# Will this change to a Trainium2 kernel pass its check?

The kernel runs 3 model parts in a row (vitl, musicgen, llama1b) on the 8 cores of one Trainium2 chip. It is written with Tile and Bass and kept as a source tree under src/, which a build step joins into one file. The check builds it, runs it in the instruction-level simulator with the race detector on, and compares the outputs with a reference. The source before the change passes.

## The change

~~~diff
--- a/src/schedule.py
+++ b/src/schedule.py
@@ -89,10 +89,9 @@
     fold.products(k, "vitl_fold", [vitl_mlp.products(v)], 3)
     consts.fill(k, 4, 2, v.wo[:, 0:512])
     vitl_attn.divide(k, v, 1)
-    vitl_attn.turn(k, v, 1, (0,))
     own[0].sums()
     k.stream.some(3, "load_w1", behind=[first.recv[1]], depth=3)
-    vitl_attn.turn(k, v, 1, (1,))
+    vitl_attn.turn(k, v, 1)
     own[0].scales()
     fold.biases(k, "vitl_fold_out", [vitl_mlp.products(v)], 3)
     vitl_mlp.prepare(k, v)
@@ -125,9 +124,9 @@
     out[0].open()
     mg_prepare.source_flip(k, m)
     mg_prepare.scale(k, m, "wk", "g_a", range(4))
-    mg_prepare.source(k, m)
     consts.fill(k, 3, 3, v.wo[:, 0:512])
     out[0].sums()
+    mg_prepare.source(k, m)
     k.stream.some(4, "load_w2", behind=[first.recv[1]], depth=3)
     consts.fill(k, 2, 3, v.wo[:, 0:512])
     out[0].scales()
@@ -195,8 +194,8 @@
     x.scatter_half(first)
     mg_attn.peaks(k, m, 1)
     cross[0].open()
+    cross[0].sums()
     fold.products(k, "mg_fold_m", mg_prepare.products(m, "mlp"), 3)
-    cross[0].sums()
     k.stream.some(4, "load_w4", behind=[first.recv[1]], depth=3)
     cross[0].scales()
     fold.biases(k, "mg_fold_m_out", mg_prepare.products(m, "mlp"), 3)
~~~

## Review

The diff moves three things in src/schedule.py: vitl_attn.turn for tile 0 past own[0].sums, mg_prepare.source past out[0].sums, and cross[0].sums ahead of fold.products. Which calls stand before and after the moved turn, and where do own, out and first come from?

~~~text
$ cat -n src/schedule.py | sed -n '50,129p'
50	    vitl_enter.load(k, v)
51	    k.first.load(k.nc.scalar)
52	    v.cols.load(k.nc.scalar)
53	    vitl_enter.load_biases(k, v)
54	    consts.build(k)
55	    mine, theirs, last = v.loads(), m.loads(), l.loads()
56	    k.stream.plan([*mine, *theirs[:9]])
57	    for both in (last[0:2], last[2:4]):
58	        k.stream.by_turns(both)
59	    k.stream.plan([*theirs[9:], *last[4:]])
60	    k.stream.some(3, "load_first")
61	    k.gains.load(k.nc.sync)
62	    consts.preload(k, F.Exp)
63	    vitl_enter.scales(k, v)
64	    k.first.spread(7)
65	    for w in k.half:
66	        vitl_enter.leave(k, v, w.h)
67	        x.normed(w)
68	    llama_merge.diagonals(k, l)
69	    consts.rest(k)
70	    v.cols.spread(6)
71	    consts.fill(k, 7, 1, v.wk[:, 0:4, :])
72	    vitl_enter.heads(k, v, 0)
73	    k.stream.some(12, "load_entry", behind=[second.hT])
74	    vitl_enter.heads(k, v, 1)
75	def vitl(k, v, m, l, merging):
76	    x, (first, second) = k.x, k.half
77	    own = [vitl_own.attention(k, v, h) for h in (0, 1)]
78	    out = [vitl_own.result(k, v, h) for h in (0, 1)]
79	    vitl_attn.peaks(k, v, 0)
80	    consts.fill(k, 8, 4, v.wk[:, 0:4, :])
81	    vitl_attn.divide(k, v, 0)
82	    vitl_attn.turn(k, v, 0)
83	    vitl_attn.weigh(k, v, 0)
84	    vitl_attn.project(k, v, 0)
85	    x.scatter_half(first)
86	    vitl_attn.peaks(k, v, 1)
87	    own[0].open()
88	    k.gains.spread(3)
89	    fold.products(k, "vitl_fold", [vitl_mlp.products(v)], 3)
90	    consts.fill(k, 4, 2, v.wo[:, 0:512])
91	    vitl_attn.divide(k, v, 1)
92	    vitl_attn.turn(k, v, 1, (0,))
93	    own[0].sums()
94	    k.stream.some(3, "load_w1", behind=[first.recv[1]], depth=3)
95	    vitl_attn.turn(k, v, 1, (1,))
96	    own[0].scales()
97	    fold.biases(k, "vitl_fold_out", [vitl_mlp.products(v)], 3)
98	    vitl_mlp.prepare(k, v)
99	    vitl_attn.weigh(k, v, 1)
100	    own[0].normalize()
101	    own[0].leave()
102	    x.normed(first)
103	    vitl_attn.project(k, v, 1)
104	    x.scatter_half(second)
105	    own[0].low()
106	    vitl_mlp.scale(k, v)
107	    consts.preload(k, F.Sigmoid)
108	    fold.products(k, "mg_fold", mg_prepare.products(m, "attn"), 3)
109	    fold.biases(k, "mg_fold_out", mg_prepare.products(m, "attn"), 3)
110	    own[1].open()
111	    consts.fill(k, 8, 2, v.wo[:, 0:512])
112	    vitl_mlp.up(k, v, 0)
113	    k.stream.some(7, "load_c2", behind=[first.hT])
114	    own[1].sums()
115	    vitl_mlp.down(k, v, 0, (0,))
116	    mg_prepare.scale(k, m, "wq", "g_a", range(4))
117	    vitl_mlp.down(k, v, 0, (1,))
118	    x.scatter_half(first)
119	    own[1].scales()
120	    own[1].normalize()
121	    own[1].leave()
122	    x.normed(second)
123	    mg_prepare.scale(k, m, "wq", "g_a", range(4, 8))
124	    own[1].low()
125	    out[0].open()
126	    mg_prepare.source_flip(k, m)
127	    mg_prepare.scale(k, m, "wk", "g_a", range(4))
128	    mg_prepare.source(k, m)
129	    consts.fill(k, 3, 3, v.wo[:, 0:512])
~~~

The first hunk changes lines 92-95: turn for index 0 now follows own[0].sums and the load_w1 stream; own and out come from vitl_own at lines 77-78, first from k.half at line 76. Where are sums, turn, source, open, scales and products defined?

~~~text
$ grep -rnE 'def (sums|turn|source|source_flip|open|scales|products|biases|attention|result|divide|weigh|some|peaks|slot|fill)\b' src
src/vitl/mlp.py:6:def products(p):
src/vitl/attn.py:7:def peaks(k, p, h, tiles=BOTH):
src/vitl/attn.py:9:def divide(k, p, h, tiles=BOTH):
src/vitl/attn.py:11:def turn(k, p, h, tiles=BOTH):
src/vitl/attn.py:13:def weigh(k, p, h, tiles=BOTH):
src/vitl/enter.py:14:def scales(k, p):
src/vitl/own.py:4:def attention(k, p, h):
src/vitl/own.py:6:def result(k, p, h):
src/musicgen/cross.py:16:def peaks(k, p, h, tiles=BOTH):
src/musicgen/cross.py:18:def divide(k, p, h, tiles=BOTH):
src/musicgen/cross.py:20:def turn(k, p, h, tiles=BOTH):
src/musicgen/cross.py:22:def weigh(k, p, h, tiles=BOTH):
src/musicgen/attn.py:13:def peaks(k, p, h, tiles=BOTH):
src/musicgen/attn.py:15:def divide(k, p, h, tiles=BOTH):
src/musicgen/attn.py:17:def turn(k, p, h, tiles=BOTH):
src/musicgen/attn.py:19:def weigh(k, p, h, tiles=BOTH):
src/musicgen/own.py:2:def attention(k, h, rows):
src/musicgen/own.py:6:def result(k, h):
src/musicgen/prepare.py:4:def source_flip(k, p):
src/musicgen/prepare.py:14:def source(k, p):
src/musicgen/prepare.py:25:def products(p, name):
src/common/mix.py:3:def turn(k, name, w, values, tiles=(0, 1)):
src/common/mix.py:63:def products(k, s, w, t, pairs):
src/common/owner.py:11:    def open(self):
src/common/owner.py:20:    def sums(self):
src/common/owner.py:42:    def scales(self):
src/common/stream.py:13:    def some(self, n, name, behind=(), depth=DEPTH):
src/common/consts.py:87:def fill(k, n, bank, rows=None):
src/common/fold.py:2:def products(k, name, parts, bank):
src/common/fold.py:13:def biases(k, name, parts, bank):
src/common/softmax.py:14:def peaks(k, name, w, keys, causal=False, tiles=(0, 1)):
src/common/softmax.py:32:def divide(k, name, w, keys, tiles=(0, 1)):
src/llama1b/merge.py:26:    def some(self, n, half):
~~~

The definitions are listed: open, sums and scales are in src/common/owner.py at lines 11, 20 and 42, the moved sums among them. Which PSUM banks, semaphores and engines does sums use, and what do scales and open do around it?

~~~text
$ cat -n src/common/owner.py | sed -n '1,80p'
1	from src.common.ops import A, F, QUAD, quarter
2	COLS = slice(0, 256)
3	def both(k, w):
4	    return [(k.consts.ident[:], w.top[:]), (k.consts.ident[:], w.low[:])]
5	class Own:
6	    def __init__(self, k, name, w, parts, out, norm=True):
7	        self.k, self.name, self.w, self.parts, self.out, self.norm = k, name, w, parts, out, norm
8	        self.bank, self.side = (k.banks.of(w.h, 0, i) for i in (0, 1))
9	    def section(self, step):
10	        return self.k.section(f"{self.name}_{step}")
11	    def open(self):
12	        k, c = self.k, self.k.consts
13	        with self.section("open") as s:
14	            for i, (lhsT, rows) in enumerate(self.parts):
15	                ins = k.nc.tensor.matmul(self.bank[:, COLS], lhsT=lhsT, rhs=rows, start=i == 0, stop=False)
16	            if self.norm:
17	                ins = k.nc.tensor.matmul(self.side[:, 0:2], lhsT=c.unit[:], rhs=c.eps[:, 0:2], start=True, stop=False)
18	            s.pe(ins)
19	            s.until(s.pe, self.bank, *k.tensors_of(*(x for pair in self.parts for x in pair)), *([self.side, c.unit, c.eps] if self.norm else []))
20	    def sums(self):
21	        k, nc, w, m, bank = self.k, self.k.nc, self.w, self.w.moments, self.bank
22	        with self.section("sums") as s:
23	            for t in (0, 1):
24	                for q in range(4):
25	                    ins = nc.tensor.matmul(bank[QUAD * q : QUAD * q + QUAD, COLS], lhsT=k.consts.sel[:, t, :], rhs=w.recv[t][:, quarter(q)],
26	                                           start=False, stop=t == 1)
27	            free = s.pe.sem, s.pe(ins)
28	            if self.norm:
29	                dve = s.dve
30	                nc.vector.wait_ge(*free)
31	                n = dve(nc.vector.bn_stats(out=m.raw[:, 0, :], in_=bank[:, COLS]))
32	                free = dve.sem, n
33	                nc.vector.wait_ge(dve.sem, n)
34	                n = dve(nc.vector.bn_aggr(out=m.mv[:], in_=m.raw[:, 0, :]))
35	                nc.vector.wait_ge(dve.sem, n)
36	                dve(nc.vector.scalar_tensor_tensor(out=m.mv[:, 1:2], in0=m.mv[:, 0:1], scalar=m.mv[:, 0:1], in1=m.mv[:, 1:2], op0=A.mult, op1=A.add))
37	                s.until(dve, m.raw, m.mv)
38	            nc.scalar.wait_ge(*free)
39	            s.act(nc.scalar.activation(out=self.out[:], in_=bank[:, COLS], func=F.Copy))
40	            s.until(s.act, self.out, bank)
41	            s.until(s.pe, *w.recv, k.consts.sel)
42	    def scales(self):
43	        k, nc, m, side = self.k, self.k.nc, self.w.moments, self.side
44	        with self.section("scales") as s:
45	            p = s.pe(nc.tensor.matmul(side[:, 0:2], lhsT=k.consts.avg[:], rhs=m.mv[:], start=False, stop=True))
46	            nc.vector.wait_ge(s.pe.sem, p)
47	            n = s.dve(nc.vector.tensor_copy(out=m.rs[:, 0:2], in_=side[:, 0:2]))
48	            nc.vector.wait_ge(s.dve.sem, n)
49	            s.dve(nc.vector.tensor_copy(out=m.mean[:], in_=m.rs[:, 0:1]))
50	            s.ends(s.dve, m.mean)
51	            n = s.dve(nc.vector.scalar_tensor_tensor(out=m.rs[:, 2:3], in0=m.rs[:, 0:1], scalar=m.rs[:, 0:1], in1=m.rs[:, 1:2],
52	                                                     op0=A.mult, op1=A.subtract, reverse1=True))
53	            nc.gpsimd.wait_ge(s.dve.sem, n)
54	            s.pool(nc.gpsimd.tensor_tensor(out=m.rs[:, 3:4], in0=m.rs[:, 2:3], in1=k.consts.power[:], op=A.pow))
55	            s.until(s.pe, m.mv, k.consts.avg)
56	            s.until(s.dve, side)
57	            s.until(s.pool, m.rs, k.consts.power)
58	    def normalize(self):
59	        nc, w, m = self.k.nc, self.w, self.w.moments
60	        with self.section("norm") as s:
61	            n = s.dve(nc.vector.tensor_scalar(out=w.centred[:], in0=self.bank[:, COLS], scalar1=m.mean[:], scalar2=None, op0=A.subtract))
62	            nc.vector.wait_ge(s.dve.sem, n)
63	            s.dve(nc.vector.tensor_scalar(out=w.yn[:], in0=w.centred[:], scalar1=m.rs[:, 3:4], scalar2=None, op0=A.mult))
64	            s.until(s.dve, w.yn, w.centred, m.mean, m.rs, self.bank)
65	    def leave(self):
66	        spread(self.k, f"{self.name}_leave", self.w, self.w.yn, self.k.consts.comp, self.w.yT)
67	    def low(self):
68	        w = self.w
69	        with self.section("low") as s:
70	            s.dve(self.k.nc.vector.tensor_tensor(out=w.low[:], in0=self.bank[:, COLS], in1=self.out[:], op=A.subtract))
71	            s.until(s.dve, w.low, self.out, self.bank)
72	def spread(k, name, w, rows, sel, out):
73	    nc, side = k.nc, k.banks.of(w.h, 0, 1)
74	    n = sel.shape[1]
75	    with k.section(name) as s:
76	        for e in (0, 1):
77	            ins = nc.tensor.matmul(side[:, 128 + n * e : 128 + n * e + n], lhsT=rows[:, e::2], rhs=sel[:], start=True, stop=True)
78	        nc.vector.wait_ge(s.pe.sem, s.pe(ins))
79	        s.dve(nc.vector.tensor_copy(out=out[:].rearrange("p (q e i) -> p e q i", q=4, e=2),
80	                                    in_=side[:, 128 : 128 + 2 * n].rearrange("p (e q i) -> p e q i", q=4, e=2)))
~~~

sums accumulates into self.bank from w.recv with tensor, then reads the bank with vector and scalar, writing self.out at line 39, and Own takes out as an argument at line 6. src/vitl/own.py is in the grep's list: which parts and out tiles do attention and result pass to Own?

~~~text
$ cat -n src/vitl/own.py | sed -n '1,20p'
1	from src.common.owner import Own, both
2	def bias(k, row):
3	    return k.consts.bias[:], row[:]
4	def attention(k, p, h):
5	    return Own(k, f"vitl_own{h}", k.half[h], [(k.consts.perm[:], p.xown[h][:]), bias(k, p.b_o)], k.half[h].top)
6	def result(k, p, h):
7	    return Own(k, f"vitl_out{h}", k.half[h], [*both(k, k.half[h]), bias(k, p.b_down)], p.y[h])
~~~

The definitions list put source at line 14 of src/musicgen/prepare.py and source_flip at line 4, and of the two only source changes its order relative to out[0].sums in the second hunk. Which tiles, banks and engines do source, source_flip and products read and write?

~~~text
$ cat -n src/musicgen/prepare.py | sed -n '1,50p'
1	from src.common.banks import b16
2	from src.common import fold
3	from src.common.ops import F, group
4	def source_flip(k, p):
5	    nc, bank = k.nc, k.banks[2]
6	    with k.section("mg_source_flip") as s:
7	        b = b16(bank)
8	        for j in range(6):
9	            ins = nc.tensor.transpose(b[:, 128 * j : 128 * j + 128], p.mem[:, j::6], k.consts.ident[:])
10	        nc.scalar.wait_ge(s.pe.sem, s.pe(ins))
11	        s.act(nc.scalar.activation(out=p.memT[:].rearrange("p j t -> p (j t)"), in_=b[:, 0:768], func=F.Copy))
12	        s.until(s.pe, p.mem, k.consts.ident)
13	        s.until(s.act, p.memT, bank)
14	def source(k, p):
15	    nc, bank = k.nc, k.banks[2]
16	    with k.section("mg_source") as s:
17	        group(k, s, bank[:, 0:128], [(p.ck[:, j, :], p.memT[:, j, :]) for j in range(6)])
18	        n = group(k, s, bank[:, 128:256], [(p.memT[:, j, :], p.cv[:, j, :]) for j in range(6)])
19	        nc.vector.wait_ge(s.pe.sem, n)
20	        s.dve(nc.vector.tensor_copy(out=p.kT[:], in_=bank[:, 0:128]))
21	        s.dve(nc.vector.tensor_copy(out=p.v[:], in_=bank[:, 128:256]))
22	        s.dve(nc.vector.memset(p.zero[:], 0.0))
23	        s.until(s.pe, p.memT, p.ck, p.cv)
24	        s.until(s.dve, p.kT, p.v, p.zero, bank)
25	def products(p, name):
26	    return {"attn": [([p.wq, p.wk, p.wv], "b_a", p.bias, None)], "cross": [([p.cq], "b_c", p.cbias, None)], "mlp": [([p.up], "b_m", p.ubias, None)]}[name]
27	def scale(k, p, name, gain, tiles=range(8)):
28	    fold.scale(k, f"mg_scale_{name}", [getattr(p, name)], gain, tiles)
~~~

result at line 7 passes p.y[h] as out, so out[0].sums writes v.y[0]; source reads memT, ck, cv and bank 2 and writes kT, v and zero. A hazard opens if y[0] shares bytes with these tiles, as source now runs after that write. Where does src place y, ck, cv, memT, kT, mem and zero?

~~~text
$ grep -rnE '\b(y|ck|cv|memT|kT|mem|zero)\b *(=|\[|,|\()|"(y|ck|cv|memT|kT|mem|zero|vitl_y[^"]*)"|arena' src
src/vitl/attn.py:4:    return lambda t: [(k.half[i].kT, 192) for i in (0, 1)]
src/vitl/plan.py:7:        a, ins = k.arena, k.ins
src/vitl/plan.py:14:        self.y = [a.place("vitl_y", f"vitl_y{h}", [128, 256], BF16) for h in (0, 1)]
src/vitl/own.py:7:    return Own(k, f"vitl_out{h}", k.half[h], [*both(k, k.half[h]), bias(k, p.b_down)], p.y[h])
src/musicgen/cross.py:13:    return lambda t: [(p.kT, SOURCE)]
src/musicgen/cross.py:23:    mix.mix(k, "mg_cross", k.half[h], sources(p), p.zero[:], tiles=tiles)
src/musicgen/attn.py:9:    before = [(k.half[0].kT, 192)] if h else []
src/musicgen/attn.py:10:    return lambda t: before + [(k.half[h].kT, 96 * t + 96)]
src/musicgen/plan.py:5:        a, ins = k.arena, k.ins
src/musicgen/plan.py:8:        self.ck, self.cv = (a.place(f"mg_{n}", f"mg_{n}", [128, 6, 128], BF16) for n in ("ck", "cv"))
src/musicgen/plan.py:12:        self.mem = a.place("vitl_entry", "mem", [128, 768], BF16)
src/musicgen/plan.py:13:        self.memT = a.place("vitl_entry", "memT", [128, 6, 128], BF16)
src/musicgen/plan.py:14:        self.kT = a.place("heads", "mem_kT", [128, 128], BF16)
src/musicgen/plan.py:19:        self.zero = a.place("const", "mg_zero", [128, 1], F32)
src/musicgen/plan.py:25:        return [(self.mem, i["mem"][:, :]), (self.ck, source("w_ck")), (self.cv, source("w_cv")),
src/musicgen/prepare.py:9:            ins = nc.tensor.transpose(b[:, 128 * j : 128 * j + 128], p.mem[:, j::6], k.consts.ident[:])
src/musicgen/prepare.py:11:        s.act(nc.scalar.activation(out=p.memT[:].rearrange("p j t -> p (j t)"), in_=b[:, 0:768], func=F.Copy))
src/musicgen/prepare.py:12:        s.until(s.pe, p.mem, k.consts.ident)
src/musicgen/prepare.py:13:        s.until(s.act, p.memT, bank)
src/musicgen/prepare.py:17:        group(k, s, bank[:, 0:128], [(p.ck[:, j, :], p.memT[:, j, :]) for j in range(6)])
src/musicgen/prepare.py:18:        n = group(k, s, bank[:, 128:256], [(p.memT[:, j, :], p.cv[:, j, :]) for j in range(6)])
src/musicgen/prepare.py:20:        s.dve(nc.vector.tensor_copy(out=p.kT[:], in_=bank[:, 0:128]))
src/musicgen/prepare.py:22:        s.dve(nc.vector.memset(p.zero[:], 0.0))
src/musicgen/prepare.py:23:        s.until(s.pe, p.memT, p.ck, p.cv)
src/musicgen/prepare.py:24:        s.until(s.dve, p.kT, p.v, p.zero, bank)
src/schedule.py:148:    own = [mg_own.attention(k, h, v.y[h]) for h in (0, 1)]
src/schedule.py:154:    seen = x.gather_rows(6, v.y[0], first.rows, 24, hold=True)
src/schedule.py:270:    seen = x.gather_rows(7, v.y[1], second.rows, 24, hold=True)
src/schedule.py:281:    x.gather_rows(4, l.y, l.all, 12)
src/common/norm.py:4:        self.raw = k.arena.place(region, f"{name}_raw", [128, n, 6], F32)
src/common/norm.py:5:        self.mv = k.arena.place(region, f"{name}_mv", [128, 2 * n], F32)
src/common/norm.py:6:        self.rs = k.arena.place(region, f"{name}_rs", [128, 4 * n], F32)
src/common/norm.py:7:        self.mean = k.arena.place(region, f"{name}_mean", [128, 1], F32)
src/common/arena.py:34:PLAN["vitl_y"] = PLAN["mg_ck"]
src/common/work.py:5:        place, self.h = k.arena.place, h
src/common/work.py:12:        self.kT = place("heads", f"kT{h}", [128, HALF], BF16)
src/common/core.py:2:from src.common.arena import Arena
src/common/core.py:37:        self.arena, self.banks = Arena(tc.nc), Banks(tc.nc)
src/common/project.py:10:        s.dve(nc.vector.tensor_scalar(out=w.kT[:], in0=bank[:, 192:384], scalar1=bk, scalar2=None, op0=A.add))
src/common/project.py:19:            s.until(s.dve, w.hT, w.qT, w.kT, biases, k.banks.of(w.h, 0, 1))
(56 lines in all)
~~~

Line 34 of src/common/arena.py sets region vitl_y equal to region mg_ck, so y[0], y[1] and ck likely share bytes; memT and mem lie in vitl_entry, kT in heads, zero in const. At what offsets are these regions, and do any of them overlap?

~~~text
$ cat -n src/common/arena.py | sed -n '1,75p'
1	from src.common.ops import BF16, F32
2	SIZE = {BF16: 2, F32: 4}
3	BASE, END = 16512, 229344
4	KB = 1024
5	WEIGHTS = {
6	    "vitl_wq": 2 * KB, "vitl_wk": 2 * KB, "vitl_wv": 2 * KB, "vitl_wo": 2 * KB,
7	    "vitl_up": 8 * KB, "vitl_down": 8 * KB,
8	    "mg_wq": 2 * KB, "mg_wk": 2 * KB, "mg_wv": 2 * KB, "mg_wo": 2 * KB,
9	    "mg_cq": 2 * KB, "mg_ck": 1536, "mg_cv": 1536, "mg_co": 2 * KB,
10	    "mg_up": 8 * KB, "mg_down": 8 * KB,
11	    "llama_gate": 32 * KB, "llama_up": 32 * KB, "llama_down": 32 * KB,
12	}
13	WORK = {
14	    "all": 2 * 4 * KB,
15	    "hT": 2 * 3 * KB,
16	    "send": 4 * 2 * KB,
17	    "recv": 4 * 2 * KB,
18	    "probs": 4 * 1536,
19	    "flipT": 4 * 1536,
20	    "heads": 3840,
21	    "own": 2 * 2 * KB,
22	    "const": 7 * KB,
23	}
24	def _ends(start, sizes):
25	    out = {}
26	    for name, size in sizes.items():
27	        out[name] = (start, start + size)
28	        start += size
29	    return out, start
30	PLAN, _w = _ends(0, WEIGHTS)
31	_work, _top = _ends(_w, WORK)
32	PLAN |= _work
33	PLAN["vitl_entry"] = PLAN["llama_down"]
34	PLAN["vitl_y"] = PLAN["mg_ck"]
35	PLAN["vitl_rows"] = (PLAN["vitl_wq"][0], PLAN["vitl_wo"][1])
36	PLAN["mg_rows"] = (PLAN["mg_wq"][0], PLAN["mg_wo"][1])
37	PLAN["llama_hid"] = (PLAN["vitl_up"][0], PLAN["vitl_down"][1])
38	assert BASE + _top <= END, BASE + _top - END
39	class Arena:
40	    def __init__(self, nc):
41	        self.nc, self.used = nc, {}
42	    def place(self, region, name, shape, dtype, at=None):
43	        lo, hi = PLAN[region]
44	        size = SIZE[dtype]
45	        for n in shape[1:]:
46	            size *= n
47	        if at is None:
48	            at = self.used.get(region, 0)
49	            self.used[region] = at + (size + 31) // 32 * 32
50	        assert lo + at + size <= hi, (region, name, at, size, hi - lo)
51	        return self.nc.alloc_sbuf_tensor_at(name, list(shape), dtype, offset=BASE + lo + at)
~~~

Both regions start at one offset and place counts used per region name (lines 48-49), so y[0], 256 BF16 or 512 bytes, lies on the first 512 bytes of ck, 6 times 128 BF16 or 1536 bytes. Where are section, until, ends and tensors_of defined?

~~~text
$ grep -rnE 'def (until|ends|section|tensors_of|pe|act|dve|dma|_?sem|__call__|__enter__|__exit__|of|at|by|load|plan|release|wait\w*)\b|^class |tile_(critical|release|wait|set)|add_(dep|instruction|alloc)\w*|track|dep_tracking' src/common
src/common/norm.py:2:class Moments:
src/common/owner.py:5:class Own:
src/common/owner.py:9:    def section(self, step):
src/common/arena.py:39:class Arena:
src/common/work.py:3:class Half:
src/common/core.py:6:class Count:
src/common/core.py:9:    def __call__(self, ins, by=1):
src/common/core.py:13:class Section:
src/common/core.py:19:    def __enter__(self):
src/common/core.py:20:        self.guard = self.core.tc.tile_critical(name=self.name, done=self.done)
src/common/core.py:23:    def ends(self, count, *tensors):
src/common/core.py:25:    def until(self, count, *tensors):
src/common/core.py:29:    def __exit__(self, *exc):
src/common/core.py:34:class Core:
src/common/core.py:40:    def section(self, name):
src/common/core.py:50:    def tensors_of(self, *views, but=()):
src/common/banks.py:2:class Banks:
src/common/banks.py:5:    def of(self, half, tile, i):
src/common/stream.py:4:class Stream:
src/common/stream.py:8:    def plan(self, loads):
src/common/stream.py:22:        with core.tc.tile_critical(name=name, done=done):
src/common/consts.py:4:class Consts:
src/common/vectors.py:3:class Gains:
src/common/vectors.py:13:    def load(self, engine):
src/common/vectors.py:32:class Columns:
src/common/vectors.py:42:    def load(self, engine):
src/common/exchange.py:3:class Exchange:
~~~

Section in src/common/core.py wraps Tile's tile_critical at line 20, with ends and until at lines 23 and 25. The overlap of y[0] and ck makes this file decisive: how does a section order overlapping memory, and what does until tell Tile?

~~~text
$ cat -n src/common/core.py | sed -n '1,60p'
1	from concourse import mybir
2	from src.common.arena import Arena
3	from src.common.banks import Banks
4	ENGINES = ("pe", "act", "dve", "pool", "sp")
5	SETS = 4
6	class Count:
7	    def __init__(self, sem):
8	        self.sem, self.n = sem, 0
9	    def __call__(self, ins, by=1):
10	        ins.then_inc(self.sem, by)
11	        self.n += by
12	        return self.n
13	class Section:
14	    def __init__(self, core, name):
15	        self.core, self.name, self.done, self.last = core, name, {}, []
16	        turn = core.turn % SETS
17	        core.turn += 1
18	        self.counts = self.pe, self.act, self.dve, self.pool, self.sp = [Count(s) for s in core.sets[turn]]
19	    def __enter__(self):
20	        self.guard = self.core.tc.tile_critical(name=self.name, done=self.done)
21	        self.guard.__enter__()
22	        return self
23	    def ends(self, count, *tensors):
24	        self.done.setdefault((count.sem, count.n), []).extend(t[:] for t in tensors)
25	    def until(self, count, *tensors):
26	        self.last.append((count, tensors))
27	    def rest(self, *tensors):
28	        self.last += [(count, tensors) for count in self.counts]
29	    def __exit__(self, *exc):
30	        for count, tensors in [*self.last, *((count, ()) for count in self.counts)]:
31	            if count.n:
32	                self.done.setdefault((count.sem, count.n), []).extend(t[:] for t in tensors)
33	        return self.guard.__exit__(*exc)
34	class Core:
35	    def __init__(self, tc, ins, outs):
36	        self.tc, self.nc, self.ins, self.outs = tc, tc.nc, ins, outs
37	        self.arena, self.banks = Arena(tc.nc), Banks(tc.nc)
38	        self.sets = [[tc.alloc_semaphore(f"s{i}_{e}") for e in ENGINES] for i in range(SETS)]
39	        self.turn = 0
40	    def section(self, name):
41	        return Section(self, name)
42	    def half_banks(self, h):
43	        return [self.banks.of(h, 1, i) for i in (0, 1)]
44	    def pool_after(self, tensor):
45	        g = self.nc.gpsimd
46	        with self.section("pool_after") as s:
47	            g.keepalive_nop([g.lower_ap(tensor[:])])
48	            s.pool(g.nop())
49	            s.until(s.pool, tensor)
50	    def tensors_of(self, *views, but=()):
51	        found = {v.tensor.name: v.tensor for v in (x[:] for x in views)}
52	        for t in but:
53	            found.pop(t[:].tensor.name, None)
54	        return list(found.values())
~~~

Section collects done, a map from semaphore and count to released tensors, and passes it to tile_critical; it has no address test of its own. So Section itself puts no order between the y[0] write and the ck read. Where does lib define tile_critical, and what reports a read of bytes that another tensor has overwritten?

~~~text
$ grep -rnE 'def tile_critical|def alloc_sbuf_tensor_at|overwritten|another tensor|uninitiali[sz]ed|stale|class .*(Race|Shadow|Owner)|last_writer|owned by' lib/concourse
(library or docs, not printed)
~~~

The grep pointed to tile_critical at line 849 of lib/concourse/tile_rust.pyi and to check_uninitialized_reads at line 176 of timeline_sim.py. Does tile_rust.pyi say whether tile_critical orders sections that touch overlapping addresses, and in program order?

~~~text
$ cat -n lib/concourse/tile_rust.pyi | sed -n '845,920p'
(library or docs, not printed)
~~~

The stub at tile_rust.pyi lines 849-855 gives the signature only and does not show the ordering, which stays open. y[0] overlapping ck, found in arena.py lines 34 and 48-51, weighs most. What do the docs pages say of overlapping fixed-address tensors and tile_critical order?

~~~text
$ grep -rnE 'overlap|alias|alloc_sbuf_tensor_at|tile_critical|program order|another tensor|overwrit' docs
(library or docs, not printed)
~~~

The docs lines pointed to programming-models/02-tile.md line 48, on hand-placed pool tiles that may overlap, where Tile adds waits; trace-analysis.md line 167 mentions buffer life ending at an overlap. They did not show tile_critical's order for fixed-address tensors, so that stays open. Does the check report source's read of ck after the y[0] write?

## Verdict

1. The second hunk moves mg_prepare.source behind out[0].sums in src/schedule.py; the other hunks delay a turn and advance cross[0].sums.
2. vitl/own.py line 7 makes out[0] an Own whose out is p.y[0], and owner.py line 39 writes that tile with scalar during sums.
3. arena.py line 34 gives vitl_y the range of mg_ck. Lines 48-49 count placement per region name, so y[0] (256 x 2 = 512 bytes, vitl/plan.py line 14) and ck (6 x 128 x 2 = 1536 bytes, musicgen/plan.py line 8) both start at offset 0. y[0] covers ck[:, 0:2, :].
4. Before, source read ck (prepare.py line 17) and released it through until (line 23), then sums wrote y[0]. Now the write is traced first and nothing reloads ck between in the printed lines. tensor then reads bytes that belong to y[0]. A wait from the write to the read would fix the order, not the contents.
5. Open: how tile_critical orders the two sections was not shown, so a race report is possible; the simulator likely rejects the read as another tensor's, otherwise values are wrong.
6. Open: banks, semaphores and recv around the moved turn, and bank 3 of fold.products against cross[0].sums, were not read through. They weigh less than step 4, which likely comes out as a bad read.

Forecast: bad read.

## The check

~~~text
tile_stack_vitl_musicgen_llama1b.py: 37 modules, 1473 lines
E   concourse.bass_interp.WorkerFailure: Worker process crashed during simulation: 1 (exit code 1), 2 (exit code 1), 4 (exit code 1), 5 (exit code 1), 6 (exit code 1), 8 (exit code 1)
E   Worker 1 raised RuntimeError: Attempt to read data for sbuf tensor timed_kernel/mg_ck_188 (id: 100) accessed memory that's potentially conflicting with
E     - timed_kernel/vitl_y0_164 (debug: Some(OpDebugInfo(OpDebugInfoData { op_name: None, tensorizer_id: None, filename: Some("tile_stack_vitl_musicgen_llama1b.py"), lineno: Some(77), bass_funcname: Some("common_arena__Arena.place"), kernel_name: Some("test_tile_stack_vitl_musicgen_llama1b:timed_kernel"), 
E    [len(self.mem_ids) = 170]
E   caused by RuntimeError: in instruction I-1252: OpDebugInfo(OpDebugInfoData { op_name: None, tensorizer_id: None, filename: Some("tile_stack_vitl_musicgen_llama1b.py"), lineno: Some(24), bass_funcname: Some("common_ops__group"), kernel_name: Some("test_tile_stack_vitl_musicgen_llama1b:timed_kernel"), 
E   (The other workers' errors are in this exception's `raised`, and on stderr.)
1 failed
~~~

## Finding the cause

The check did report it: tensor mg_ck was read at instruction I-1252 in group, with bytes of vitl_y0 in the way. The printed arena.py sums leave little room, so y[0] may need another home or the order must go back. Which tensors sit in each region, and which regions have gaps?

~~~text
$ grep -rnE 'place\(|_rows"|HALF *=|SOURCE *=|PLAN\[' src
src/vitl/plan.py:9:        self.wq, self.wk, self.wv = (a.place(f"vitl_{n}", f"vitl_{n}", [128, 8, 128], BF16) for n in ("wq", "wk", "wv"))
src/vitl/plan.py:10:        self.wo = a.place("vitl_wo", "vitl_wo", [128, 1024], BF16)
src/vitl/plan.py:11:        self.up = a.place("vitl_up", "vitl_up", [128, 8, 512], BF16)
src/vitl/plan.py:12:        self.down = a.place("vitl_down", "vitl_down", [128, 4, 1024], BF16)
src/vitl/plan.py:13:        entry = lambda name, shape, dtype=BF16: a.place("vitl_entry", name, shape, dtype)
src/vitl/plan.py:14:        self.y = [a.place("vitl_y", f"vitl_y{h}", [128, 256], BF16) for h in (0, 1)]
src/vitl/plan.py:17:        self.b_o, self.b_down = (a.place("const", f"vitl_{n}", [4, 256], BF16) for n in ("b_o", "b_down"))
src/vitl/plan.py:18:        self.gate = [a.place("flipT", f"vitl_gate{m}", [128, 192], F32, at=768 * m) for m in range(4)]
src/vitl/plan.py:23:        self.bup = a.place("const", "vitl_up_bias", [128, 4], F32)
src/vitl/plan.py:24:        self.bgate = a.place("const", "vitl_gate_bias", [128, 4], F32)
src/musicgen/config.py:1:SOURCE = 128
src/musicgen/plan.py:7:        self.wq, self.wk, self.wv, self.cq = (a.place(f"mg_{n}", f"mg_{n}", [128, 8, 128], BF16) for n in ("wq", "wk", "wv", "cq"))
src/musicgen/plan.py:8:        self.ck, self.cv = (a.place(f"mg_{n}", f"mg_{n}", [128, 6, 128], BF16) for n in ("ck", "cv"))
src/musicgen/plan.py:9:        self.wo, self.co = (a.place(f"mg_{n}", f"mg_{n}", [128, 1024], BF16) for n in ("wo", "co"))
src/musicgen/plan.py:10:        self.up = a.place("mg_up", "mg_up", [128, 8, 512], BF16)
src/musicgen/plan.py:11:        self.down = a.place("mg_down", "mg_down", [128, 4, 1024], BF16)
src/musicgen/plan.py:12:        self.mem = a.place("vitl_entry", "mem", [128, 768], BF16)
src/musicgen/plan.py:13:        self.memT = a.place("vitl_entry", "memT", [128, 6, 128], BF16)
src/musicgen/plan.py:14:        self.kT = a.place("heads", "mem_kT", [128, 128], BF16)
src/musicgen/plan.py:15:        self.v = a.place("heads", "mem_v", [128, 128], BF16)
src/musicgen/plan.py:16:        self.bias = a.place("const", "mg_bias", [128, 3], F32)
src/musicgen/plan.py:17:        self.cbias = a.place("const", "mg_cbias", [128, 1], F32)
src/musicgen/plan.py:18:        self.ubias = a.place("const", "mg_ubias", [128, 4], F32)
src/musicgen/plan.py:19:        self.zero = a.place("const", "mg_zero", [128, 1], F32)
src/common/norm.py:4:        self.raw = k.arena.place(region, f"{name}_raw", [128, n, 6], F32)
src/common/norm.py:5:        self.mv = k.arena.place(region, f"{name}_mv", [128, 2 * n], F32)
src/common/norm.py:6:        self.rs = k.arena.place(region, f"{name}_rs", [128, 4 * n], F32)
src/common/norm.py:7:        self.mean = k.arena.place(region, f"{name}_mean", [128, 1], F32)
src/common/arena.py:33:PLAN["vitl_entry"] = PLAN["llama_down"]
src/common/arena.py:34:PLAN["vitl_y"] = PLAN["mg_ck"]
src/common/arena.py:35:PLAN["vitl_rows"] = (PLAN["vitl_wq"][0], PLAN["vitl_wo"][1])
src/common/arena.py:36:PLAN["mg_rows"] = (PLAN["mg_wq"][0], PLAN["mg_wo"][1])
src/common/arena.py:37:PLAN["llama_hid"] = (PLAN["vitl_up"][0], PLAN["vitl_down"][1])
src/common/arena.py:42:    def place(self, region, name, shape, dtype, at=None):
src/common/arena.py:43:        lo, hi = PLAN[region]
src/common/work.py:6:        tiles = lambda region, name: [place(region, f"{name}{2 * h + t}", [TILE, 1024], BF16, at=(2 * h + t) * 2048) for t in (0, 1)]
src/common/work.py:8:        self.rows = place("vitl_rows", f"vitl_rows{h}", [128, 8, 256], BF16)
src/common/work.py:9:        self.rows1 = place("mg_rows", f"mg_rows{h}", [128, 8, 256], BF16)
src/common/work.py:10:        self.hT = place("hT", f"hT{h}", [128, 8, 8, OWN], BF16)
src/common/work.py:11:        self.qT = place("heads", f"qT{h}", [128, HALF], BF16)
(86 lines in all)
~~~

The rows of plan.py and work.py show where many tensors lie, but no gap of 1024 bytes; vitl_entry lies over llama_down. The list stopped at 40 of 86 lines. What do the lines after the second hunk run between the new source and the later uses of v.y?

~~~text
$ cat -n src/schedule.py | sed -n '120,199p'
120	    own[1].leave()
121	    x.normed(second)
122	    mg_prepare.scale(k, m, "wq", "g_a", range(4, 8))
123	    own[1].low()
124	    out[0].open()
125	    mg_prepare.source_flip(k, m)
126	    mg_prepare.scale(k, m, "wk", "g_a", range(4))
127	    consts.fill(k, 3, 3, v.wo[:, 0:512])
128	    out[0].sums()
129	    mg_prepare.source(k, m)
130	    k.stream.some(4, "load_w2", behind=[first.recv[1]], depth=3)
131	    consts.fill(k, 2, 3, v.wo[:, 0:512])
132	    out[0].scales()
133	    consts.fill(k, 2, 3, v.wo[:, 0:512])
134	    out[0].normalize()
135	    out[0].leave()
136	    x.normed(first)
137	    mg_prepare.scale(k, m, "wk", "g_a", range(4, 8))
138	    vitl_mlp.up(k, v, 1)
139	    fold.products(k, "mg_fold_c", mg_prepare.products(m, "cross"), 3)
140	    mg_prepare.scale(k, m, "wv", "g_a")
141	    fold.biases(k, "mg_fold_c_out", mg_prepare.products(m, "cross"), 3)
142	    consts.preload(k, F.Exp)
143	    consts.fill(k, 3, 3, v.wo[:, 0:512])
144	    return out[1]
145	def musicgen(k, v, m, l, merging, out):
146	    x, (first, second) = k.x, k.half
147	    own = [mg_own.attention(k, h, v.y[h]) for h in (0, 1)]
148	    cross = [mg_own.cross(k, h) for h in (0, 1)]
149	    result = mg_own.result(k, 0)
150	    mg_attn.heads(k, m, 0)
151	    k.stream.some(7, "load_c3", behind=[first.hT])
152	    k.pool_after(first.hT)
153	    seen = x.gather_rows(6, v.y[0], first.rows, 24, hold=True)
154	    mg_attn.peaks(k, m, 0)
155	    vitl_mlp.down_pe(k, v, 1, (0,))
156	    mg_attn.divide(k, m, 0)
157	    mg_attn.turn(k, m, 0)
158	    vitl_mlp.down_out(k, v, 1, (0,))
159	    mg_attn.weigh(k, m, 0)
160	    mg_attn.project(k, m, 0)
161	    vitl_mlp.down_pe(k, v, 1, (1,))
162	    x.scatter_half(first)
163	    vitl_mlp.down_out(k, v, 1, (1,))
164	    x.scatter_half(second)
165	    out.open()
166	    own[0].open()
167	    mg_prepare.scale(k, m, "cq", "g_c")
168	    merging.some(3, 0)
169	    own[0].sums()
170	    k.stream.some(5, "load_w3", behind=[first.recv[1]], depth=3)
171	    consts.fill(k, 2, 3)
172	    own[0].scales()
173	    consts.fill(k, 2, 3)
174	    own[0].normalize()
175	    own[0].leave()
176	    x.normed(first)
177	    out.sums()
178	    own[0].low()
179	    merging.some(3, 0)
180	    out.scales()
181	    merging.some(2, 0)
182	    out.normalize()
183	    out.leave()
184	    x.normed(second)
185	    mg_cross.query(k, m, 0)
186	    k.stream.some(7, "load_c4", behind=[first.hT])
187	    mg_cross.peaks(k, m, 0)
188	    merging.some(2, 1)
189	    mg_cross.divide(k, m, 0)
190	    mg_cross.turn(k, m, 0)
191	    mg_cross.weigh(k, m, 0)
192	    mg_cross.project(k, m, 0)
193	    mg_attn.heads(k, m, 1)
194	    x.scatter_half(first)
195	    mg_attn.peaks(k, m, 1)
196	    cross[0].open()
197	    cross[0].sums()
198	    fold.products(k, "mg_fold_m", mg_prepare.products(m, "mlp"), 3)
199	    k.stream.some(4, "load_w4", behind=[first.recv[1]], depth=3)
~~~

Lines 147 and 153 use v.y in musicgen, and the earlier list has a use of v.y[1] at line 270 of the source before the change, so a new home has to stay free past vitl; the rows tensors fill the spans of the attention weights. Does the const region, 7 KB, have 1024 bytes to spare, given the tensors placed there by src/common?

~~~text
$ grep -rnE 'place\(|"const"|= *lambda|const\(' src/common
src/common/norm.py:4:        self.raw = k.arena.place(region, f"{name}_raw", [128, n, 6], F32)
src/common/norm.py:5:        self.mv = k.arena.place(region, f"{name}_mv", [128, 2 * n], F32)
src/common/norm.py:6:        self.rs = k.arena.place(region, f"{name}_rs", [128, 4 * n], F32)
src/common/norm.py:7:        self.mean = k.arena.place(region, f"{name}_mean", [128, 1], F32)
src/common/arena.py:22:    "const": 7 * KB,
src/common/arena.py:42:    def place(self, region, name, shape, dtype, at=None):
src/common/work.py:6:        tiles = lambda region, name: [place(region, f"{name}{2 * h + t}", [TILE, 1024], BF16, at=(2 * h + t) * 2048) for t in (0, 1)]
src/common/work.py:8:        self.rows = place("vitl_rows", f"vitl_rows{h}", [128, 8, 256], BF16)
src/common/work.py:9:        self.rows1 = place("mg_rows", f"mg_rows{h}", [128, 8, 256], BF16)
src/common/work.py:10:        self.hT = place("hT", f"hT{h}", [128, 8, 8, OWN], BF16)
src/common/work.py:11:        self.qT = place("heads", f"qT{h}", [128, HALF], BF16)
src/common/work.py:12:        self.kT = place("heads", f"kT{h}", [128, HALF], BF16)
src/common/work.py:13:        self.v = place("heads", f"v{h}", [TILE, 2, 128], BF16)
src/common/work.py:14:        self.mixT = place("heads", f"mixT{h}", [128, HALF], BF16)
src/common/work.py:15:        self.probs = [place("probs", f"probs{2 * h + t}", [TILE, 2, 384], BF16, at=(2 * h + t) * 1536) for t in (0, 1)]
src/common/work.py:16:        self.flipT = [place("flipT", f"flipT{2 * h + t}", [128, 768], BF16, at=(2 * h + t) * 1536) for t in (0, 1)]
src/common/work.py:17:        self.hC = place("probs", f"hC{h}", [128, 8, HALF], BF16, at=3072 * h)
src/common/work.py:18:        self.hidT = place("probs", f"hidT{h}", [128, 4, HALF], BF16, at=3072 * h)
src/common/work.py:19:        self.peak, self.total, self.inv = ([place("const", f"{n}{2 * h + t}", [TILE, 2], F32) for t in (0, 1)] for n in ("peak", "total", "inv"))
src/common/work.py:20:        own = lambda name, cols: place("own", f"{name}{h}", [128, cols], BF16)
src/common/work.py:23:        self.centred = place("send", f"centred{h}", [128, 256], F32, at=4096 * h)
src/common/work.py:24:        self.moments = Moments(k, "const", f"m{h}")
src/common/stream.py:42:    part = lambda x, j, at: x[:, j : min(j + step, rows), at : min(at + RUN, cols)]
src/common/consts.py:6:        place = lambda name, shape, dtype=BF16: k.arena.place("const", name, shape, dtype)
src/common/consts.py:7:        self.ident = place("ident", [128, 128])
src/common/consts.py:8:        self.mask = place("mask", [TILE, TILE])
src/common/consts.py:9:        self.sel = place("sel", [TILE, 2, QUAD])
src/common/consts.py:10:        self.sel12 = place("sel12", [TILE, QUAD])
src/common/consts.py:11:        self.avg = place("avg", [128, 128], F32)
src/common/consts.py:12:        self.avg4 = place("avg4", [4 * OWN, 4 * OWN], F32)
src/common/consts.py:13:        self.perm = place("perm", [4 * OWN, 128])
src/common/consts.py:14:        self.comp = place("comp", [128, 4 * OWN])
src/common/consts.py:15:        self.odd = place("odd", [128, 2 * OWN])
src/common/consts.py:16:        self.pick = place("pick", [128, 2, 128])
src/common/consts.py:17:        self.bias = place("bias", [4, 128])
src/common/consts.py:18:        self.ones = place("ones", [1, OWN])
src/common/consts.py:19:        self.full = place("full", [128, 128])
src/common/consts.py:20:        self.power = place("power", [128, 1], F32)
src/common/consts.py:21:        self.unit = place("unit", [1, 128], F32)
src/common/consts.py:22:        self.eps = place("eps", [1, 4], F32)
(47 lines in all)
~~~

Common tensors on the printed lines leave part of the const region free, but the list ended before src/common/vectors.py and src/llama1b was not in it. Which further tensors go into const under src/llama1b, so that the two y tiles of 512 bytes each may or may not fit?

~~~text
$ grep -rnE '"const"|OWN *[,=]|TILE|place *= |own\(|Moments\(|= place\(' src/llama1b
src/llama1b/down.py:3:def down(k, p, groups, columns=(0, 1, 2, 3)):
src/llama1b/down.py:29:def own(k, p):
src/llama1b/plan.py:30:            rows = behind_own(w[1024 * half : 1024 * half + 1024, :])
~~~

Under src/llama1b no line places a tensor in const, although plan.py there does match at line 30 and may place by another spelling. Every placement spelling matters for the sum. What does src/common/vectors.py place, or pass as the region const?

~~~text
$ grep -rnE 'place|const"|Moments\(' src/common/vectors.py
7:        self.rows = k.arena.place("vitl_entry", f"{name}_rows", [n // 2, 256], BF16)
8:        self.raw = k.arena.place("const", f"{name}_raw", [128, n], BF16)
9:        self.wide = k.arena.place("const", f"{name}_wide", [128, n], F32)
36:        self.row = k.arena.place("vitl_entry", f"{layer}_row", [1, width], BF16)
37:        self.wide = k.arena.place("const", f"{layer}_columns", [128, width // 128], F32)
~~~

The placements of src/llama1b/plan.py, whose line 30 was printed, are still unknown. Which regions do the llama tensors use, and does anything of theirs go in const or the vitl_y span?

~~~text
$ cat -n src/llama1b/plan.py | sed -n '1,50p'
1	from src.common.ops import BF16, F32
2	from src.common.stream import behind_own
3	from src.llama1b.config import ROWS
4	class Plan:
5	    def __init__(self, k):
6	        a, ins = k.arena, k.ins
7	        self.ins = {n.removeprefix("llama1b_"): ins[n] for n in ins if n.startswith("llama1b_")}
8	        pieces = lambda n, shape: [a.place(f"llama_{n}", f"llama_{n}{i}", shape, BF16, at=8192 * i) for i in range(4)]
9	        self.gate, self.up = pieces("gate", [128, 4, 1024]), pieces("up", [128, 4, 1024])
10	        self.down = pieces("down", [128, 2, 2048])
11	        hid = lambda name, shape, dtype=BF16: a.place("llama_hid", f"l_{name}", shape, dtype)
12	        many = lambda n, name, *spec: [hid(f"{name}{i}", *spec) for i in range(n)]
13	        self.hidT = many(4, "hidT", [128, 2, ROWS])
14	        self.g, self.u, self.act = (many(2, name, [128, 2, ROWS], F32) for name in ("g", "u", "act"))
15	        self.y = hid("y", [128, 512])
16	        self.odd = hid("odd", [128, ROWS])
17	        self.square, self.root = hid("square", [128, 8, ROWS]), hid("root", [ROWS, 2], F32)
18	        self.parts, self.scale = hid("parts", [ROWS, 2, ROWS]), hid("scale", [128, ROWS], F32)
19	        self.xg = many(2, "xg", [128, 4, ROWS])
20	        self.diag = a.place("all", "l_diag", [128, 2, 8, 128], BF16, at=0)
21	        self.xT = a.place("hT", "l_xT", [128, 8, 8, 12], BF16, at=0)
22	        w = k.half[0]
23	        self.send, self.recv = w.send, w.recv
24	        self.all = a.place("all", "l_all", [ROWS, 2048], BF16)
25	        g = self.ins["g_m"]
26	        self.gains = [("g0", g[0:1024]), ("g1", g[1024:2048])]
27	    def wide(self, name):
28	        w = self.ins[name]
29	        for half in (0, 1):
30	            rows = behind_own(w[1024 * half : 1024 * half + 1024, :])
31	            for q in (0, 2):
32	                yield rows[:, q : q + 2, :]
33	    def loads(self):
34	        rows = self.ins["w_down"][:, :].rearrange("(m p) e -> p m e", p=128)
35	        gate, up = (list(zip(t, self.wide(n))) for t, n in ((self.gate, "w_gate"), (self.up, "w_up")))
36	        return [w[i] for t in (0, 1) for w in (gate, up) for i in (t, t + 2)] + [(t, rows[:, 2 * i : 2 * i + 2, :]) for i, t in enumerate(self.down)]
~~~

vectors.py places raw, wide and columns in const (lines 8, 9, 37) with sizes by n and width, and llama1b/plan.py uses no const. The sum still needs those sizes. What are n and width, and which class builds them?

~~~text
$ cat -n src/common/vectors.py | sed -n '1,42p'
1	from src.common.banks import b16
2	from src.common.ops import BF16, F32
3	class Gains:
4	    def __init__(self, k, name, spec):
5	        self.k, self.name, self.spec = k, name, spec
6	        n = 8 * len(spec)
7	        self.rows = k.arena.place("vitl_entry", f"{name}_rows", [n // 2, 256], BF16)
8	        self.raw = k.arena.place("const", f"{name}_raw", [128, n], BF16)
9	        self.wide = k.arena.place("const", f"{name}_wide", [128, n], F32)
10	        self.at = {name: slice(8 * i, 8 * i + 8) for i, (name, _) in enumerate(spec)}
11	    def loads(self):
12	        return [(self.rows[4 * i : 4 * i + 4, :], src.rearrange("(q f) -> q f", q=4)) for i, (_, src) in enumerate(self.spec)]
13	    def load(self, engine):
14	        for dst, src in self.loads():
15	            engine.dma_start(out=dst, in_=src)
16	    def spread(self, bank):
17	        k, nc = self.k, self.k.nc
18	        rows = self.rows.shape[0]
19	        b = b16(k.banks[bank])
20	        with k.section(self.name) as s:
21	            for e in (0, 1):
22	                ins = nc.tensor.transpose(b[:, rows * e : rows * e + rows], self.rows[:, e::2], k.consts.ident[0:rows, 0:rows])
23	            nc.vector.wait_ge(s.pe.sem, s.pe(ins))
24	            for out in (self.raw, self.wide):
25	                s.dve(nc.vector.tensor_copy(out=out[:].rearrange("p (v e) -> p e v", e=2), in_=b[:, 0 : 2 * rows].rearrange("p (e v) -> p e v", e=2)))
26	            s.until(s.pe, self.rows, k.consts.ident)
27	            s.until(s.dve, self.raw, self.wide, k.banks[bank])
28	    def __getitem__(self, name):
29	        return self.wide[:, self.at[name]]
30	    def bf16(self, name):
31	        return self.raw[:, self.at[name]]
32	class Columns:
33	    def __init__(self, k, layer, spec):
34	        self.k, self.layer, self.spec = k, layer, spec
35	        width = sum(src.shape[1] for _, src in spec)
36	        self.row = k.arena.place("vitl_entry", f"{layer}_row", [1, width], BF16)
37	        self.wide = k.arena.place("const", f"{layer}_columns", [128, width // 128], F32)
38	        self.at, n = {}, 0
39	        for name, src in spec:
40	            self.at[name] = slice(n, n + src.shape[1])
41	            n += src.shape[1]
42	    def load(self, engine):
~~~

Const tensors of src/vitl/plan.py at lines 17, 23 and 24 were printed, but lines 19-22 between them did not match the grep's pattern. What else goes into const there, and where does line 14 place y?

~~~text
$ cat -n src/vitl/plan.py | sed -n '1,40p'
1	from src.common.norm import Moments
2	from src.common.ops import BF16, F32
3	from src.common.stream import behind_own
4	from src.common.vectors import Columns
5	class Plan:
6	    def __init__(self, k):
7	        a, ins = k.arena, k.ins
8	        i = self.ins = {n.removeprefix("vitl_"): ins[n] for n in ins if n.startswith("vitl_")}
9	        self.wq, self.wk, self.wv = (a.place(f"vitl_{n}", f"vitl_{n}", [128, 8, 128], BF16) for n in ("wq", "wk", "wv"))
10	        self.wo = a.place("vitl_wo", "vitl_wo", [128, 1024], BF16)
11	        self.up = a.place("vitl_up", "vitl_up", [128, 8, 512], BF16)
12	        self.down = a.place("vitl_down", "vitl_down", [128, 4, 1024], BF16)
13	        entry = lambda name, shape, dtype=BF16: a.place("vitl_entry", name, shape, dtype)
14	        self.y = [a.place("vitl_y", f"vitl_y{h}", [128, 256], BF16) for h in (0, 1)]
15	        self.xown = [entry(f"xown{h}", [96, 256]) for h in (0, 1)]
16	        self.scaled = [entry(f"xscaled{h}", [128, 192], F32) for h in (0, 1)]
17	        self.b_o, self.b_down = (a.place("const", f"vitl_{n}", [4, 256], BF16) for n in ("b_o", "b_down"))
18	        self.gate = [a.place("flipT", f"vitl_gate{m}", [128, 192], F32, at=768 * m) for m in range(4)]
19	        self.moments = Moments(k, "const", "mx", 2)
20	        self.first = [("g_a", i["g_a"][:]), ("b_a", i["b_a"][:])]
21	        self.gains = [("vitl_g_m", i["g_m"][:]), ("vitl_b_m", i["b_m"][:])]
22	        self.cols = Columns(k, "vitl", [(n, i[b][:].unsqueeze(0)) for n, b in (("bq", "b_q"), ("bk", "b_k"), ("bv", "b_v"), ("bup", "b_up"))])
23	        self.bup = a.place("const", "vitl_up_bias", [128, 4], F32)
24	        self.bgate = a.place("const", "vitl_gate_bias", [128, 4], F32)
25	    def loads(self):
26	        i = self.ins
27	        t = lambda n: behind_own(i[n][:, :])
28	        return [(self.wk, t("w_k")), (self.wq, t("w_q")), (self.wv, t("w_v")), (self.wo, i["w_o"][:, :]), (self.up, t("w_up")),
29	                (self.down, i["w_down"][:, :].rearrange("(m p) e -> p m e", p=128))]
~~~

Line 14 places both y tiles in vitl_y; the const tensors printed so far leave, by the sizes read, likely room for one tile of 512 bytes and not for two. y[1] is written by out.sums at schedule.py line 177, after source. Does src/common/consts.py place anything in const past line 22?

~~~text
$ cat -n src/common/consts.py | sed -n '1,50p'
1	from src.common.ops import A, BF16, F32, OWN, QUAD, TILE, X
2	EPS = 1e-05
3	NEVER = -float(2**100)
4	class Consts:
5	    def __init__(self, k):
6	        place = lambda name, shape, dtype=BF16: k.arena.place("const", name, shape, dtype)
7	        self.ident = place("ident", [128, 128])
8	        self.mask = place("mask", [TILE, TILE])
9	        self.sel = place("sel", [TILE, 2, QUAD])
10	        self.sel12 = place("sel12", [TILE, QUAD])
11	        self.avg = place("avg", [128, 128], F32)
12	        self.avg4 = place("avg4", [4 * OWN, 4 * OWN], F32)
13	        self.perm = place("perm", [4 * OWN, 128])
14	        self.comp = place("comp", [128, 4 * OWN])
15	        self.odd = place("odd", [128, 2 * OWN])
16	        self.pick = place("pick", [128, 2, 128])
17	        self.bias = place("bias", [4, 128])
18	        self.ones = place("ones", [1, OWN])
19	        self.full = place("full", [128, 128])
20	        self.power = place("power", [128, 1], F32)
21	        self.unit = place("unit", [1, 128], F32)
22	        self.eps = place("eps", [1, 4], F32)
23	        self.row4 = place("row4", [4 * OWN, OWN], F32)
24	        self.dummy = place("dummy", [1, 2], F32)
25	def build(k):
26	    c = k.consts = Consts(k)
27	    g, v = k.nc.gpsimd, k.nc.vector
28	    with k.section("consts") as s:
29	        n = s.pool(g.memset(c.ident[:], 1.0))
30	        s.pool(g.memset(c.power[:], -0.5))
31	        s.pool(g.memset(c.unit[:], 1.0))
32	        s.pool(g.memset(c.eps[:], 0.0))
33	        s.pool(g.memset(c.dummy[:], 0.0))
34	        z = s.pool(g.memset(c.perm[:], 0.0))
35	        g.wait_ge(s.pool.sem, n)
36	        eye = s.pool(g.affine_select(out=c.ident[:], in_=c.ident[:], pattern=[[-1, 128]], compare_op=A.is_equal,
37	                                     fill=0.0, base=0, channel_multiplier=1))
38	        g.wait_ge(s.pool.sem, z)
39	        s.pool(g.memset(c.eps[:, 1::2], EPS))
40	        v.wait_ge(s.pool.sem, eye)
41	        by_row = c.ident[0 : 4 * OWN, 0 : 4 * OWN].rearrange("p (i q) -> p i q", q=4)
42	        first = c.avg4[:, 0:OWN]
43	        n = s.dve(v.tensor_reduce(out=first, in_=by_row, axis=X, op=A.add))
44	        s.dve(v.tensor_copy(out=c.perm[:].rearrange("p (q i) -> p q i", q=4)[:, :, 0:OWN], in_=by_row.rearrange("p i q -> p q i")))
45	        v.wait_ge(s.dve.sem, n)
46	        n = s.dve(v.tensor_scalar(out=c.row4[:], in0=first, scalar1=0.25, scalar2=None, op0=A.mult))
47	        v.wait_ge(s.dve.sem, n)
48	        s.dve(v.tensor_copy(out=c.avg4[:].rearrange("p (i q) -> p i q", q=4), in_=c.row4[:].unsqueeze(2).broadcast_to([4 * OWN, OWN, 4])))
49	        s.rest(c.ident, c.power, c.unit, c.eps, c.dummy, c.perm, c.avg4, c.row4)
50	def rest(k):
~~~

Lines 23 and 24 of consts.py do add row4 and dummy, 96 and 32 bytes after rounding. The room for one y tile in const is now narrow, so the list of placements must be complete. Which lines of src name the region const, build Moments, Gains or Columns, or set OWN, TILE or QUAD?

~~~text
$ grep -rnE '"const"|Moments\(|Gains\(|Columns\(|\.gains *=|OWN *=|^(TILE|QUAD|HALF)|\bQUAD *=|\bOWN, |\("[gb]_[acm]"|"w?mg_[gb]_|HALF = ' src
src/vitl/plan.py:17:        self.b_o, self.b_down = (a.place("const", f"vitl_{n}", [4, 256], BF16) for n in ("b_o", "b_down"))
src/vitl/plan.py:19:        self.moments = Moments(k, "const", "mx", 2)
src/vitl/plan.py:20:        self.first = [("g_a", i["g_a"][:]), ("b_a", i["b_a"][:])]
src/vitl/plan.py:21:        self.gains = [("vitl_g_m", i["g_m"][:]), ("vitl_b_m", i["b_m"][:])]
src/vitl/plan.py:22:        self.cols = Columns(k, "vitl", [(n, i[b][:].unsqueeze(0)) for n, b in (("bq", "b_q"), ("bk", "b_k"), ("bv", "b_v"), ("bup", "b_up"))])
src/vitl/plan.py:23:        self.bup = a.place("const", "vitl_up_bias", [128, 4], F32)
src/vitl/plan.py:24:        self.bgate = a.place("const", "vitl_gate_bias", [128, 4], F32)
src/vitl/enter.py:2:from src.common.ops import A, HALF, OWN, flat_tiles
src/vitl/enter.py:9:        rows = p.ins["x"][HALF * h : HALF * h + HALF, :][bass.ds(pid * OWN, OWN), :]
src/vitl/enter.py:54:        s.dve(dve.tensor_tensor(out=w.yT[:].rearrange("p (j i) -> p j i", j=8), in0=p.scaled[h][:].rearrange("p (j i) -> p j i", j=8), in1=wide("b_a"), op=A.add))
src/musicgen/plan.py:16:        self.bias = a.place("const", "mg_bias", [128, 3], F32)
src/musicgen/plan.py:17:        self.cbias = a.place("const", "mg_cbias", [128, 1], F32)
src/musicgen/plan.py:18:        self.ubias = a.place("const", "mg_ubias", [128, 4], F32)
src/musicgen/plan.py:19:        self.zero = a.place("const", "mg_zero", [128, 1], F32)
src/musicgen/plan.py:20:        self.gains = [(n, self.ins[n][:]) for n in ("g_a", "b_a", "g_c", "b_c", "g_m", "b_m")]
src/schedule.py:36:    k.first, k.gains = Gains(k, "first", [*v.first, *l.gains]), Gains(k, "gains", [*v.gains, *m.gains])
src/common/arena.py:22:    "const": 7 * KB,
src/common/work.py:2:from src.common.ops import BF16, F32, HALF, OWN, TILE
src/common/work.py:19:        self.peak, self.total, self.inv = ([place("const", f"{n}{2 * h + t}", [TILE, 2], F32) for t in (0, 1)] for n in ("peak", "total", "inv"))
src/common/work.py:24:        self.moments = Moments(k, "const", f"m{h}")
src/common/project.py:1:from src.common.ops import A, F, OWN, TILE, group, tile
src/common/consts.py:1:from src.common.ops import A, BF16, F32, OWN, QUAD, TILE, X
src/common/consts.py:6:        place = lambda name, shape, dtype=BF16: k.arena.place("const", name, shape, dtype)
src/common/consts.py:12:        self.avg4 = place("avg4", [4 * OWN, 4 * OWN], F32)
src/common/consts.py:13:        self.perm = place("perm", [4 * OWN, 128])
src/common/consts.py:23:        self.row4 = place("row4", [4 * OWN, OWN], F32)
src/common/consts.py:41:        by_row = c.ident[0 : 4 * OWN, 0 : 4 * OWN].rearrange("p (i q) -> p i q", q=4)
src/common/consts.py:48:        s.dve(v.tensor_copy(out=c.avg4[:].rearrange("p (i q) -> p i q", q=4), in_=c.row4[:].unsqueeze(2).broadcast_to([4 * OWN, OWN, 4])))
src/common/vectors.py:8:        self.raw = k.arena.place("const", f"{name}_raw", [128, n], BF16)
src/common/vectors.py:9:        self.wide = k.arena.place("const", f"{name}_wide", [128, n], F32)
src/common/vectors.py:37:        self.wide = k.arena.place("const", f"{layer}_columns", [128, width // 128], F32)
src/common/ops.py:6:TILE = 96
src/common/ops.py:7:HALF = 2 * TILE
src/common/ops.py:8:OWN = 2 * 12
src/common/ops.py:9:QUAD = 32
src/llama1b/plan.py:26:        self.gains = [("g0", g[0:1024]), ("g1", g[1024:2048])]
~~~

The list completes const: src/common/consts.py, work.py, norm.py and vectors.py and both plans place there, and the sum of rounded sizes leaves more than 512 of its 7168 bytes. The order of sums before source can stay if y[0] moves off mg_ck. Does the kernel pass with y[0] in const and y[1] still in vitl_y?

The message names a read of mg_ck, in group, where vitl_y0 was the last tensor written. arena.py line 34 makes vitl_y the range of mg_ck, and lines 48-49 count each region name from 0, so y[0] lies on the first 512 of the 1536 bytes of ck. The change moved mg_prepare.source to schedule.py line 129, behind out[0].sums at line 128. Now owner.py line 39 writes p.y[0] over ck before prepare.py line 17 reads ck. The second tile, y[1], is written by out.sums at line 177, after source, so it may stay. The const region belongs to no weight, and its placements round to 6496 of 7168 bytes; 512 more make 7008.

~~~diff
--- a/src/vitl/plan.py
+++ b/src/vitl/plan.py
@@ -11,7 +11,7 @@
         self.up = a.place("vitl_up", "vitl_up", [128, 8, 512], BF16)
         self.down = a.place("vitl_down", "vitl_down", [128, 4, 1024], BF16)
         entry = lambda name, shape, dtype=BF16: a.place("vitl_entry", name, shape, dtype)
-        self.y = [a.place("vitl_y", f"vitl_y{h}", [128, 256], BF16) for h in (0, 1)]
+        self.y = [a.place(region, f"vitl_y{h}", [128, 256], BF16) for h, region in enumerate(("const", "vitl_y"))]
         self.xown = [entry(f"xown{h}", [96, 256]) for h in (0, 1)]
         self.scaled = [entry(f"xscaled{h}", [128, 192], F32) for h in (0, 1)]
         self.b_o, self.b_down = (a.place("const", f"vitl_{n}", [4, 256], BF16) for n in ("b_o", "b_down"))
~~~

The build likely accepts the placement, the read of ck finds its own bytes, and the kernel likely passes. What could still fail is the const assertion, if a size was misread, or the moved turn and cross[0].sums, whose banks and semaphores were not read through.

~~~text
tile_stack_vitl_musicgen_llama1b.py: 37 modules, 1473 lines
Relative error of output 0 in the simulator: 3.860e-03
Relative error of output 1 in the simulator: 5.912e-03
Relative error of output 2 in the simulator: 6.884e-03
1 passed
~~~

## Why

In src/common/arena.py, line 34 gives vitl_y the range of mg_ck, and lines 48-49 count placements per region name, so y[0] lay on the first 512 bytes of ck. The change put mg_prepare.source behind out[0].sums, whose activation (owner.py line 39) writes y[0]; source then read ck (prepare.py line 17). The failed run named mg_ck as the tensor read and vitl_y0 as the conflicting one. With y[0] placed in const, y[1] still in vitl_y and all three hunks of the change kept, the kernel passed.

In these runs, sums ahead of source failed while y[0] shared bytes with ck and held once y[0] had bytes of its own, whereas the original source, with shared bytes, passed with source ahead of sums.

Read before the verdict: src/schedule.py:50-129, src/common/owner.py:1-80, src/vitl/own.py:1-20, src/musicgen/prepare.py:1-50, src/common/arena.py:1-75, src/common/core.py:1-60, lib/concourse/tile_rust.pyi:845-920.
